# Will this change to a Trainium2 kernel pass its check?

The kernel runs 4 model parts in a row (moonenc, mixerb, ret350, qwenmoe) on the 8 cores of one Trainium2 chip. It is written with Tile and Bass and kept as a source tree under src/, which a build step joins into one file. The check builds it, runs it in the instruction-level simulator with the race detector on, and compares the outputs with a reference. The source before the change passes.

## The change

~~~diff
--- a/src/common/stream.py
+++ b/src/common/stream.py
@@ -2,7 +2,10 @@
 RING = 16
 def ring(tc):
     return [tc.alloc_semaphore(f"ring{i}") for i in range(RING)]
-def pieces(whole, src, n=1):
+def pieces(whole, src, n=1, columns=0):
+    if columns:
+        cols = [slice(c, c + columns) for c in range(0, whole.shape[2], columns)]
+        return [(whole, whole[:, :, c], src[:, :, c]) for c in cols]
     w = whole.shape[1] // n
     return [(whole, whole[:, w * i : w * i + w], src[:, w * i : w * i + w]) for i in range(n)]
 def issue(k, engine, loads, first, after=None):
--- a/src/mixerb/load.py
+++ b/src/mixerb/load.py
@@ -22,8 +22,8 @@
         rows = ins["mixerb_w_tu0"][first : first + 8 * n, :].rearrange("(r t) f -> t r f", t=n)
         out.append((t["w_tu0"], t["w_tu0"][at : at + n], rows))
     out.append((t["td_raw"], t["td_raw"], ins["mixerb_w_td0"].rearrange("(b p) n -> p b n", p=128)))
-    for n, parts in (("c0up", 6), ("c0down", 4)):
-        out += stream.pieces(t["w_" + n], ins["mixerb_w_" + n].rearrange("(b p) n -> p b n", p=128), parts)
+    up, down = (ins["mixerb_w_" + n].rearrange("(b p) n -> p b n", p=128) for n in ("c0up", "c0down"))
+    out += stream.pieces(t["w_c0up"], up, columns=512) + stream.pieces(t["w_c0down"], down, 4)
     return out
 def owner_order(k, t):
     for at, n, first in SEGMENTS:
--- a/src/moonenc/load.py
+++ b/src/moonenc/load.py
@@ -8,7 +8,8 @@
 def weights(k, w, i):
     out = []
     for n, rows in (("w_k", KB), ("w_q", KB), ("w_v", KB), ("w_o", KB), ("w_up", KB), ("w_down", 128)):
-        out += stream.pieces(w[n], k.ins["moonenc_" + n][i].rearrange("(b p) n -> p b n", p=rows))
+        src = k.ins["moonenc_" + n][i].rearrange("(b p) n -> p b n", p=rows)
+        out += stream.pieces(w[n], src, columns=416)
     return out
 def gains(k, engine, t):
     with k.nc.allow_non_contiguous_dma(reason="gains as columns, once"):
--- a/src/ret350/load.py
+++ b/src/ret350/load.py
@@ -17,7 +17,7 @@
     out = []
     for n in names:
         src = k.ins["ret350_" + n].rearrange("(b p) n -> p b n", p=128)
-        out += stream.pieces(t["r" + n], src, {"w_up": 2, "w_down": 4}.get(n, 1))
+        out += stream.pieces(t["r" + n], src, 4 if n == "w_down" else 1, 512 if n == "w_up" else 0)
     return out
 def turns(k, t):
     nc, a, half = k.nc, k.arena, k.half
--- a/src/schedule.py
+++ b/src/schedule.py
@@ -62,7 +62,7 @@
         ret350_load.fade(k, rt, (2,))
         tables.load(k, ACT.Gelu_apprx_tanh)
         warm.run(k, 12, 3)
-        stream.issue(k, nc.sync, l1, 6, after="heads0")
+        stream.issue(k, nc.sync, l1, 9, after="heads0")
         mixerb_load.small(k, mx)
         qwenmoe_load.small(k, qw)
         moonenc.finish(k, me, layers[0], 0, me["x"], me["x"])
@@ -71,19 +71,19 @@
         moonenc.tokens_out(k, me, layers[1], 1)
         ret350_load.fade(k, rt, (3,))
         warm.run(k, 14, 3)
-        stream.issue(k, nc.sync, lm[0:6], 12, after="qkv1")
+        stream.issue(k, nc.sync, lm[0:6], 18, after="qkv1")
         moonenc.heads_out(k, me, layers[1], 1)
         tables.load(k, ACT.Gelu_apprx_tanh)
         ret350_load.turns(k, rt)
         warm.run(k, 10, 3)
-        stream.issue(k, nc.sync, lm[6:12], 18, after="heads1")
+        stream.issue(k, nc.sync, lm[6:12], 24, after="heads1")
         moonenc.finish(k, me, layers[1], 1, mx["xm"], mx["xm"][:, 0:416])
         mixerb.rows_out(k, mx)
         ret350_load.pick_rows(k, rt)
         mixerb.prepare(k, mx)
         warm.run(k, 33, 3)
         mixerb.channels_out(k, mx)
-        stream.issue(k, nc.sync, lm[12:] + lr[0:5], 24, after="chans")
+        stream.issue(k, nc.sync, lm[12:] + lr[0:5], 30, after="chans")
         qwenmoe_load.tables(k, qw)
         warm.run(k, 18, 3)
         mixerb.up(k, mx)
@@ -93,13 +93,13 @@
         mixerb.flip(k, mx)
         ret350_load.fold_rows(k, k.ticks[0], rt, ("w_v", "w_g"))
         warm.run(k, 20, 3)
-        stream.issue(k, nc.sync, lr[5:10], 31, after="hr")
+        stream.issue(k, nc.sync, lr[5:12], 37, after="hr")
         ret350.retain(k, rt)
         warm.run(k, 17, 0)
-        stream.issue(k, nc.sync, lr[10:], 36, after="po1")
-        stream.issue(k, nc.sync, qwenmoe_load.weight(k, qw, "w_k", "raw"), 37)
-        stream.issue(k, nc.sync, qwenmoe_load.weight(k, qw, "w_q", "raw_q"), 38)
-        stream.issue(k, nc.sync, qwenmoe_load.weight(k, qw, "w_v", "raw_v"), 39)
+        stream.issue(k, nc.sync, lr[12:], 44, after="po1")
+        stream.issue(k, nc.sync, qwenmoe_load.weight(k, qw, "w_k", "raw"), 45)
+        stream.issue(k, nc.sync, qwenmoe_load.weight(k, qw, "w_q", "raw_q"), 46)
+        stream.issue(k, nc.sync, qwenmoe_load.weight(k, qw, "w_v", "raw_v"), 47)
         ret350.up(k, rt, mx["y1T"])
         tables.load(k, ACT.Exp)
         y0 = exchange.rows_to_rank0(k, "y0", 0, mx["xm"][:, 0:416], k.outs[0], own)
@@ -109,7 +109,7 @@
         ret350.down(k, rt)
         qwenmoe.rows_out(k, qw, rt["y2T"])
         ret350.flip(k, rt)
-        stream.issue(k, nc.sync, qwenmoe_load.weight(k, qw, "w_o", "qw_o"), 40, after="n")
+        stream.issue(k, nc.sync, qwenmoe_load.weight(k, qw, "w_o", "qw_o"), 48, after="n")
         warm.run(k, 20, 3)
         qwenmoe_load.fold_q(k, k.ticks[0], qw)
         exchange.store(k, [y0, y1])
~~~

## Review

The change splits weight loads by column and shifts the ring indices in src/schedule.py. This read is to find out how src/common/stream.py assigns ring semaphores, and which waits guard their reuse.

~~~text
$ cat -n src/common/stream.py | sed -n '1,60p'
1	from concourse import mybir
2	RING = 16
3	def ring(tc):
4	    return [tc.alloc_semaphore(f"ring{i}") for i in range(RING)]
5	def pieces(whole, src, n=1):
6	    w = whole.shape[1] // n
7	    return [(whole, whole[:, w * i : w * i + w], src[:, w * i : w * i + w]) for i in range(n)]
8	def issue(k, engine, loads, first, after=None):
9	    at = 0
10	    while at < len(loads):
11	        n = at + 1
12	        while n < len(loads) and loads[n][0] is loads[at][0]:
13	            n += 1
14	        done = {(k.ring[(first + i) % RING], 16): [loads[at][0]] for i in range(at, n)}
15	        with k.tc.tile_critical(name=f"load{first + at}", done=done) as section:
16	            for i in range(at, n):
17	                engine.dma_start(out=loads[i][1], in_=loads[i][2]).then_inc(k.ring[(first + i) % RING], 16)
18	        if after is not None and at == 0:
19	            sync = mybir.DependencyInfo(mybir.DependencyClass.Sync, mybir.DependencyReason.DATA)
20	            k.tc.add_manual_dep(section, k.landed[after].ins.name, sync, reason="the exchange goes first")
21	        at = n
~~~

The result shows ring slot (first + i) modulo 16, increment 16 per load, and a done map keyed by (semaphore, 16) per tile. This read asks which order and indices src/schedule.py gives the issues of l0 and l1.

~~~text
$ cat -n src/schedule.py | sed -n '1,70p'
1	from src.common import arena, consts, exchange, stream, tables, ticks, warm
2	from src.common.types import ACT, BF16
3	from src.mixerb import load as mixerb_load
4	from src.mixerb import plan as mixerb_plan
5	from src.mixerb import run as mixerb
6	from src.moonenc import config as moonenc_config
7	from src.moonenc import load as moonenc_load
8	from src.moonenc import plan as moonenc_plan
9	from src.moonenc import run as moonenc
10	from src.qwenmoe import load as qwenmoe_load
11	from src.qwenmoe import plan as qwenmoe_plan
12	from src.qwenmoe import run as qwenmoe
13	from src.ret350 import config as ret350_config
14	from src.ret350 import load as ret350_load
15	from src.ret350 import plan as ret350_plan
16	from src.ret350 import run as ret350
17	class Kernel:
18	    def __init__(self, tc, ins, outs):
19	        self.tc, self.nc, self.ins, self.outs = tc, tc.nc, ins, outs
20	        self.arena = arena.Arena(self.nc)
21	        self.c = self.arena.pack(arena.CONST, arena.SMALL_MOONENC, consts.plan())
22	        self.warm = tc.alloc_semaphore("warm")
23	        self.landed, self.credits = {}, {}
24	        self.ticks, self.ring = ticks.alloc(tc), stream.ring(tc)
25	        self.rows = exchange.ring_of_rows(self.nc)
26	        self.res = self.nc.dram_tensor("res", [8, 32, 1024], BF16)[:, :, :]
27	def run(tc, ins, outs):
28	    k = Kernel(tc, ins, outs)
29	    me, layers = moonenc_plan.place(k.arena)
30	    mx, rt, qw = mixerb_plan.place(k.arena), ret350_plan.place(k.arena), qwenmoe_plan.place(k.arena)
31	    landing = [w[n] for w in layers for n in ("qkv_all", "mix_all")] + [mx["h_all"], mx["z_all"], rt["hr_all"], rt["po0_all"], rt["po1_all"]]
32	    landing += [qw["n_all"], qw["mix0_all"], qw["mix1_all"], qw["y3_0_all"], qw["y3_1_all"], k.res, *k.rows]
33	    with tc.manual_schedule(), exchange.enter(tc, landing) as k.cc:
34	        nc, own = k.nc, moonenc_config.SEGMENTS
35	        l0, l1 = (moonenc_load.weights(k, w, i) for i, w in enumerate(layers))
36	        lm = mixerb_load.weights(k, mx)
37	        lr = ret350_load.weights(k, rt, ("w_k", "w_q", "w_v", "w_g", "w_o", "w_up", "w_down"))
38	        nc.vector.memset(k.c["first"], 0.0)
39	        tables.load(k, ACT.Exp)
40	        k.pid = nc.sync.partition_id()
41	        moonenc_load.tokens(k, nc.sync, k.pid, me["x16"], "moonenc_x")
42	        ret350_load.decay(k, nc.scalar, rt)
43	        moonenc_load.gains(k, nc.scalar, me)
44	        stream.issue(k, nc.sync, l0[0:3], 0)
45	        moonenc_load.turns(k, nc.scalar, me)
46	        consts.build(nc, k.c)
47	        ret350_load.iotas(k, rt)
48	        consts.build_late(nc, k.c)
49	        warm.run(k, 14, 3)
50	        moonenc.start(k, me)
51	        k.half = nc.vector.partition_id() % 2
52	        ret350_load.gaps(k, rt)
53	        ret350_load.fade(k, rt, (0,))
54	        moonenc.tokens_out(k, me, layers[0], 0)
55	        moonenc_load.tables(k, me)
56	        ret350_load.fade(k, rt, (1,))
57	        warm.run(k, 14, 3)
58	        stream.issue(k, nc.sync, l0[3:], 3, after="qkv0")
59	        moonenc_load.biases(k, me)
60	        ret350_load.small(k, rt)
61	        moonenc.heads_out(k, me, layers[0], 0)
62	        ret350_load.fade(k, rt, (2,))
63	        tables.load(k, ACT.Gelu_apprx_tanh)
64	        warm.run(k, 12, 3)
65	        stream.issue(k, nc.sync, l1, 6, after="heads0")
66	        mixerb_load.small(k, mx)
67	        qwenmoe_load.small(k, qw)
68	        moonenc.finish(k, me, layers[0], 0, me["x"], me["x"])
69	        tables.load(k, ACT.Exp)
70	        moonenc.normed_rows(k, me, 0, 1)
~~~

Lines 44, 58 and 65 issue l0[0:3] at 0, l0[3:] at 3 and l1 at 6, before the change. Hazards: piece counts against the new starts, a semaphore slot reused before its waits, bytes left unwritten, columns past a row end, and per-piece waits that a reader may miss. This read asks how many loads src/mixerb/load.py places before c0up in lm, so that the slices lm[0:6], lm[6:12] and lm[12:] can be counted.

~~~text
$ cat -n src/mixerb/load.py | sed -n '1,60p'
1	from concourse import bass
2	from src.common import stream
3	from src.mixerb.config import OWN, WIDTH
4	from src.moonenc.config import SEGMENTS
5	def small(k, t):
6	    nc, ins = k.nc, k.ins
7	    for n in ("g_t0", "b_t0"):
8	        row = ins["mixerb_" + n].rearrange("(o n) -> o n", o=1)
9	        nc.sync.dma_start(out=t[n], in_=row.to_broadcast([OWN, WIDTH]))
10	    nc.sync.dma_start(out=t["b_tu0"], in_=ins["mixerb_b_tu0"].rearrange("(m p) -> m p", p=128))
11	    with nc.allow_non_contiguous_dma(reason="columns, once"):
12	        for n in ("g_c0", "b_c0"):
13	            nc.sync.dma_start(out=t[n], in_=ins["mixerb_" + n].rearrange("(b p) -> p b", p=128))
14	    nc.sync.dma_start(out=t["b_c0up"], in_=ins["mixerb_b_c0up"].rearrange("(m p) -> m p", p=128))
15	    nc.sync.dma_start(out=t["b_c0down"], in_=ins["mixerb_b_c0down"].rearrange("(o n) -> o n", o=1))
16	    for at, n, first in SEGMENTS:
17	        b = ins["mixerb_b_td0"].rearrange("(n o) -> n o", o=1)[bass.ds(first + k.pid * n, n), :]
18	        nc.sync.dma_start(out=t["b_td16"][at : at + n, :], in_=b)
19	def weights(k, t):
20	    ins, out = k.ins, []
21	    for at, n, first in SEGMENTS:
22	        rows = ins["mixerb_w_tu0"][first : first + 8 * n, :].rearrange("(r t) f -> t r f", t=n)
23	        out.append((t["w_tu0"], t["w_tu0"][at : at + n], rows))
24	    out.append((t["td_raw"], t["td_raw"], ins["mixerb_w_td0"].rearrange("(b p) n -> p b n", p=128)))
25	    for n, parts in (("c0up", 6), ("c0down", 4)):
26	        out += stream.pieces(t["w_" + n], ins["mixerb_w_" + n].rearrange("(b p) n -> p b n", p=128), parts)
27	    return out
28	def owner_order(k, t):
29	    for at, n, first in SEGMENTS:
30	        src = t["td_raw"][:, :, first : first + 8 * n].rearrange("p b (r t) -> p b r t", t=n)
31	        k.nc.gpsimd.tensor_copy(t["w_td0"][:, :, :, at : at + n], src)
~~~

lm holds one load per SEGMENTS entry, one td_raw, and the pieces. This grep asks for the numeric sizes in moonenc, which decide the piece counts.

~~~text
$ grep -rnE '^(FF|FB|NB|KB|WIDTH|SEGMENTS|OWN|TB|TF|CH|HIDDEN|V|QK|RB|TOKENS|Q|CHUNKS|BLOCK|HEAD|HEADS|ROT|HALF|F)\b.*=|, .*= |SLOT_|SLAB|SPARE|ret350 =|^[A-Z_0-9]+ = ' src/moonenc/config.py
1:TOKENS = 640
2:WIDTH = 416
3:HEADS = 8
4:HEAD = 52
5:ROT = 32
6:BLOCK = 160
7:FF = 1664
8:EPS = 1e-05
9:SCALE = 0.138675049
10:OWN = 80
11:KB = 104
12:NB = 4
13:FB = 13
14:CHUNKS = 5
15:SEGMENTS = [(0, 32, 128), (32, 32, 384), (64, 16, 0)]
16:SPLIT = {}
~~~

This grep asks for the mixerb sizes.

~~~text
$ grep -rnE = src/mixerb/config.py
1:TOKENS = 640
2:WIDTH = 768
3:FIRST = 416
4:OWN = 80
5:CH = 96
6:TF = 384
7:TB = 3
8:FF = 3072
9:FB = 24
10:NB = 6
11:EPS = 1e-06
12:GROUPS = [(0, 6), (6, 12), (12, 18), (18, 24)]
13:SPLIT = {}
~~~

This grep asks for the ret350 sizes.

~~~text
$ grep -rnE = src/ret350/config.py
1:TOKENS = 512
2:WIDTH = 1024
3:FIRST = 768
4:OWN = 64
5:QK = 256
6:HALF = 128
7:V = 512
8:Q = 256
9:RB = 8
10:NB = 6
11:FF = 2048
12:FB = 16
13:EPS_RMS = 1e-06
14:EPS_LN = 1e-05
15:K_SCALE = 0.0625
16:SEGMENTS = [(0, 32, 0), (32, 32, 256)]
17:_HEAD = ("core_a", "core_b")
18:SPLIT = {
~~~

This grep asks for the lines of src that read the tiles loaded by pieces, or that pass a tile to a critical section, in the moonenc folder.

~~~text
$ grep -rnE 'w\["w_|w_up|w_down|tile_critical|w_o"|w_k|w_q|w_v' src/moonenc
src/moonenc/output.py:9:    with k.tc.tile_critical(name="output", done=done):
src/moonenc/output.py:15:            mm = nc.tensor.matmul(out, t["hT"][:, b, :], w["w_o"][:, b, :], start=b == 0, stop=b == NB - 1)
src/moonenc/output.py:20:        done[s.pe, 2] = [w["mix_all"], t["hT"], w["w_o"], k.c["ident"], a.pairs[1][:]]
src/moonenc/plan.py:5:    ("w_q", [KB, NB, WIDTH], BF16),
src/moonenc/plan.py:6:    ("w_k", [KB, NB, WIDTH], BF16),
src/moonenc/plan.py:7:    ("w_v", [KB, NB, WIDTH], BF16),
src/moonenc/plan.py:8:    ("w_o", [KB, NB, WIDTH], BF16),
src/moonenc/plan.py:9:    ("w_up", [KB, NB, FF], BF16),
src/moonenc/plan.py:10:    ("w_down", [128, FB, WIDTH], BF16),
src/moonenc/run.py:20:    with k.tc.tile_critical(name="head", done=done):
src/moonenc/normed.py:8:    with k.tc.tile_critical(name="normed", done=done):
src/moonenc/ffn.py:10:    with k.tc.tile_critical(name="ffn", done=done):
src/moonenc/ffn.py:17:                    lhs = w["w_up"][:, b, m * 128 : m * 128 + 128]
src/moonenc/ffn.py:28:                mm = nc.tensor.matmul(out, t["hid"][:, m, :], w["w_down"][:, m, :], start=False, stop=m == FB - 1)
src/moonenc/ffn.py:32:        done[s.pe, 3] = [t["hT"], w["w_up"], t["b_up"], k.c["pick"]]
src/moonenc/ffn.py:34:        done[s.pe, 4] = [t["hid"], w["w_down"], t["b_down"], k.c["ones"], *(p[:] for p in a.pairs[1:4])]
src/moonenc/load.py:10:    for n, rows in (("w_k", KB), ("w_q", KB), ("w_v", KB), ("w_o", KB), ("w_up", KB), ("w_down", 128)):
src/moonenc/qkv.py:5:    banks = {"w_k": a.bank(1, 0), "w_q": a.bank(1, 1), "w_v": a.bank(2, 0)}
src/moonenc/qkv.py:6:    out = {n: t["qkv"][:, :, HEAD * i : HEAD * i + HEAD] for i, n in enumerate(("w_q", "w_k", "w_v"))}
src/moonenc/qkv.py:8:    with k.tc.tile_critical(name="qkv", done=done):
src/moonenc/qkv.py:15:        nc.vector.tensor_copy(out["w_k"], by_head(banks["w_k"])).then_inc(s.dve, 1)
src/moonenc/qkv.py:17:        nc.scalar.copy(out["w_q"], by_head(banks["w_q"])).then_inc(s.act, 1)
src/moonenc/qkv.py:19:        nc.vector.tensor_copy(out["w_v"], by_head(banks["w_v"])).then_inc(s.dve, 1)
src/moonenc/qkv.py:20:        done[s.pe, 3] = [t["hT"], w["w_q"], w["w_k"], w["w_v"], k.c["ones"], *(a.pairs[i][:] for i in (1, 2, 3))]
~~~

This grep asks for the readers of mixerb w_c0up and w_c0down.

~~~text
$ grep -rnE 'w_c0|tile_critical|td_raw|w_tu0|done' src/mixerb
src/mixerb/tokens.py:6:    done = {}
src/mixerb/tokens.py:7:    with k.tc.tile_critical(name="mixer_tokens", done=done):
src/mixerb/tokens.py:13:                mm = nc.tensor.matmul(out, t["w_tu0"][:, r, m * 128 : m * 128 + 128], t["h_all"][:, r, :], start=False, stop=r == 7)
src/mixerb/tokens.py:29:        done[s.pe, 3] = [t["b_tu0"], t["w_tu0"], t["h_all"], k.c["ident"]]
src/mixerb/tokens.py:30:        done[s.act, 3] = [t["u"], a.pairs[0][:], a.pairs[2][:]]
src/mixerb/tokens.py:31:        done[s.pe, 5] = [t["u"], t["w_td0"], *(p[:] for p in a.pairs[0:3])]
src/mixerb/tokens.py:32:        done[s.dve, 1] = [t["z"], a.pairs[1][:]]
src/mixerb/tokens.py:33:        done[s.act, 4] = [t["z"], a.pairs[1][:]]
src/mixerb/rows.py:7:    done = {}
src/mixerb/rows.py:8:    with k.tc.tile_critical(name="mixer_rows", done=done):
src/mixerb/rows.py:18:        done[s.pool, 1] = [k.c["mv"], k.c["minus_half"]]
src/mixerb/rows.py:19:        done[s.dve, 7] = [t["xm"], k.c["stats"], k.c["mv"], t["part"], t["hm"], t["g_t0"], t["b_t0"]]
src/mixerb/plan.py:17:    ("w_tu0", [OWN, 8, TF], BF16),
src/mixerb/plan.py:19:    ("w_c0up", [128, NB, FF], BF16),
src/mixerb/plan.py:42:    t |= a.pack(arena.SPARE + 5632, arena.LAND, [("td_raw", [128, TB, 8 * OWN], BF16)])
src/mixerb/plan.py:43:    t |= a.pack(arena.SLOT_A, arena.SLOT_B, [("w_c0down", [128, FB, WIDTH], BF16)])
src/mixerb/channels.py:8:    done = {}
src/mixerb/channels.py:9:    with k.tc.tile_critical(name="mixer_normed", done=done):
src/mixerb/channels.py:27:        done[s.dve, 9] = [t["z_all"], t["b_td0"], t["xm"], x2, k.c["stats"], k.c["mv"], t["hm2"], t["hmT"], t["gb32"], a.pairs[0][:]]
src/mixerb/channels.py:28:        done[s.act, 3] = [t["hmT"], t["gb32"], a.pairs[0][:]]
src/mixerb/channels.py:29:        done[s.pool, 1] = [k.c["mv"], k.c["minus_half"]]
src/mixerb/channels.py:30:        done[s.pe, 2] = [t["hm2"], k.c["ident"], k.c["ones"], a.pairs[0][:], a.pairs[2][:]]
src/mixerb/channels.py:34:    done = {}
src/mixerb/channels.py:35:    with k.tc.tile_critical(name="mixer_up", done=done):
src/mixerb/channels.py:46:                    lhs = t["w_c0up"][:, b, m * 128 : m * 128 + 128]
src/mixerb/channels.py:52:        done[s.pe, 4] = [t["hmT"], t["w_c0up"], t["b_c0up"], k.c["pick"], k.c["ones"], a.pairs[1][:], a.pairs[2][:]]
src/mixerb/channels.py:53:        done[s.act, 4] = [t["mhid"], a.pairs[1][:], a.pairs[2][:]]
src/mixerb/channels.py:54:        done[s.dve, 2] = [t["x2"], t["x2a"], t["x2b"]]
src/mixerb/channels.py:60:    done = {}
src/mixerb/channels.py:61:    with k.tc.tile_critical(name="mixer_down", done=done):
src/mixerb/channels.py:69:                lhs, rhs = t["w_c0down"][:, m, b * 128 : b * 128 + 128], t["mhid"][:, m // 6, m % 6]
src/mixerb/channels.py:76:        done[s.pe, 1] = [*(t[n] for n in ("mhid", "w_c0down", "x2a", "x2b", "b_c0down")), k.c["ident"], k.c["ones"], a.pairs[3][:]]
src/mixerb/channels.py:77:        done[s.dve, 1] = [t["y1T"], a.pairs[3][:]]
src/mixerb/channels.py:78:        done[s.act, 1] = [t["y1T"], a.pairs[3][:]]
src/mixerb/channels.py:82:    done = {}
src/mixerb/channels.py:83:    with k.tc.tile_critical(name="mixer_flip", done=done):
src/mixerb/channels.py:89:        done[s.pe, 1] = [t["y1T"], k.c["ident"], a.pairs[1][:]]
src/mixerb/channels.py:90:        done[s.act, 1] = [t["y1"], a.pairs[1][:]]
src/mixerb/load.py:22:        rows = ins["mixerb_w_tu0"][first : first + 8 * n, :].rearrange("(r t) f -> t r f", t=n)
src/mixerb/load.py:23:        out.append((t["w_tu0"], t["w_tu0"][at : at + n], rows))
(42 lines in all)
~~~

The lines show that src/moonenc/ffn.py line 17, src/mixerb/channels.py line 46 and its line 69 take slices of 128 columns of the weights; the done lines of their files list the weight tiles whole. This grep asks which pages in docs explain done and tile_critical semaphores.

~~~text
$ grep -rnE 'done=|tile_critical' docs
(library or docs, not printed)
~~~

The grep in docs pointed to docs/trainium-docs/programming-models/02-tile.md lines 118 to 160. Moonenc w_up is listed whole in done at ffn.py line 32, and mixer_up lists w_c0up whole at line 52. What does that page say about shared semaphores and tiles under several keys?

~~~text
$ cat -n docs/trainium-docs/programming-models/02-tile.md | sed -n '118,165p'
(library or docs, not printed)
~~~

For sections with done=, the page says that a listed semaphore is not incremented by its own core before the section that used it last has reached its full count, that a tile listed under more than one key counts as finished once every one of those keys is reached, and that Tile keeps the semaphore's count until the context closes. This grep asks how the ret350 up section reads rw_up and lists it in done.

~~~text
$ grep -rnE 'rw_up|rw_down|"raw|"qw_o|rtmp' src
src/qwenmoe/output.py:17:                    mm = nc.tensor.matmul(ps, lhs, t["qw_o"][:, HEADS * r + h, :], start=h == 0 and r == 0, stop=h == 1 and r == 7)
src/qwenmoe/output.py:23:        done[s.pe, 2] = [t["mix0_all"], t["mix1_all"], t["qw_o"], a.pairs[0][:]]
src/qwenmoe/project.py:28:                mm = nc.tensor.matmul(ps, t["hv"][:, b, u * 128 : u * 128 + 128], t["raw_v"][:, b, :], start=False, stop=b == 2 * NB - 1)
src/qwenmoe/project.py:34:        done[s.pe, 4] = [*(t[n] for n in ("wf_k", "wf_q", "raw_v", "nk", "hv", "b_v")), k.c["ones"], *(a.pairs[i][:] for i in (1, 2, 3))]
src/qwenmoe/plan.py:50:    t |= a.pack(tail, arena.SLAB, [("raw", [128, *RAW], BF16), ("wf_k", [128, NB, COLS], BF16)])
src/qwenmoe/plan.py:53:    on = [("raw_q", [128, *RAW], BF16), ("raw_v", [128, *RAW], BF16), ("qw_o", [128, *RAW], BF16)]
src/qwenmoe/load.py:41:    blocks, tensors = folds(t, "k", "raw")
src/qwenmoe/load.py:44:    blocks, tensors = folds(t, "q", "raw_q")
src/schedule.py:100:        stream.issue(k, nc.sync, qwenmoe_load.weight(k, qw, "w_k", "raw"), 37)
src/schedule.py:101:        stream.issue(k, nc.sync, qwenmoe_load.weight(k, qw, "w_q", "raw_q"), 38)
src/schedule.py:102:        stream.issue(k, nc.sync, qwenmoe_load.weight(k, qw, "w_v", "raw_v"), 39)
src/schedule.py:112:        stream.issue(k, nc.sync, qwenmoe_load.weight(k, qw, "w_o", "qw_o"), 40, after="n")
src/ret350/plan.py:76:    t |= a.pack(arena.SLOT_C, arena.SLAB, [("rw_up", [128, RB, FF], BF16)])
src/ret350/plan.py:77:    t |= a.pack(arena.SLOT_A, arena.SLOT_B, [("rw_down", [128, FB, WIDTH], BF16)])
src/ret350/plan.py:80:    t |= a.pack(arena.WORK, arena.WORK + 4608, [("rtmp", [128, 2, V], F32)])
src/ret350/ffn.py:45:                    lhs = t["rw_up"][:, b, m * 128 : m * 128 + 128]
src/ret350/ffn.py:54:        done[s.pe, 5] = [y1T, *(t[n] for n in ("sel", "po0_all", "po1_all", "sq", "col", "hrT", "rw_up")), *(k.c[n] for n in ("ident", "ones", "ones32")), *(a.pairs[i][:] for i in (1, 2, 3))]
src/ret350/ffn.py:62:                lhs = t["rw_down"][:, m, b * 128 : b * 128 + 128]
src/ret350/ffn.py:68:        done[s.pe, 1] = [t["rhid"], t["rw_down"], k.arena.pairs[3][:]]
src/ret350/load.py:74:        fold.on_dve(k, s, "ret_fold_" + n, blocks, t["rtmp"], [w, t["rtmp"], t["rg_f"]])
~~~

The last lines show that a slice of rw_up is taken at src/ret350/ffn.py line 45 and that the tile is listed whole at line 54. The sizes give counts: 1664 / 416 = 4 pieces for moonenc w_up, 3072 / 512 = 6 for c0up, 2048 / 512 = 4 for ret350 w_up. The starts 9, 18, 24, 30, 37, 44 to 48 then fit the list lengths 9, 9, 14 and 13. Does the changed kernel pass?

## Verdict

1. The change cuts moonenc w_up into 1664/416 = 4 column pieces, mixerb w_c0up into 3072/512 = 6, and ret350 rw_up into 2048/512 = 4. Moonenc weights of width 416 stay one piece.
2. Coverage and counts: the widths divide exactly. Layer lists have 5 + 4 = 9 loads, lm has 3 + 1 + 6 + 4 = 14, lr has 5 + 4 + 4 = 13. Starts 0, 3, 9, 18, 24, 30, 37, 44 to 48 and slices 5:12 and 12: leave no gap. Closed.
3. Ring reuse: src/common/stream.py line 14 lists each slot in done. By 02-tile.md line 157, for sections with done=, a listed semaphore is not incremented by its own core before the section that used it last has reached its full count, and Tile keeps its count until the context closes. Loads 16 apart were issued earlier on nc.sync, so that wait points backward: no semaphore race and no new cycle. Closed.
4. Readers: slices of 128 columns are taken at moonenc/ffn.py line 17, channels.py line 46 and ret350/ffn.py line 45, and the tiles are listed whole in done. When later code depends on what the body of a section with done= did with a listed tile, Tile has that code wait for the tile's value (line 153), and a tile listed under more than one key needs all of them (line 147). Closed.
5. Heaviest risk: concurrent column DMAs interleave in one tile. Their bytes are disjoint, but a detector that used bounding ranges would report a race; the lines read do not decide it. Open, likely harmless.

Forecast: passes.

## The check

~~~text
tile_stack_moonenc_mixerb_ret350_qwenmoe.py: 46 modules, 1733 lines
Relative error of output 0 in the simulator: 4.243e-03
Relative error of output 1 in the simulator: 5.078e-03
Relative error of output 2 in the simulator: 7.352e-03
Relative error of output 3 in the simulator: 8.113e-03
1 passed
~~~

## What the pass rests on

The changed kernel passed, with relative errors of 4.243e-03 to 8.113e-03; the pass does not show why. The count of column pieces per section rises from one to four for moonenc w_up, so the tile's listing under each ring key in src/common/stream.py line 14 of the old file is the chosen guard. What does the check report when the tile stands under the first key of its section alone?

The done map lists the loaded tile under the ring key of each piece, so a later reader waits until each column piece has landed. Under the first key alone, a reader such as one that uses the w_up slice taken at src/moonenc/ffn.py line 17 waits for the first column piece and for none of the other three by its done entry. The other DMA writes are then likely unordered with the matmul reads, and the race detector should report a data race (RaceCondition) in the run.

~~~diff
--- a/src/common/stream.py
+++ b/src/common/stream.py
@@ -14,7 +14,7 @@
         n = at + 1
         while n < len(loads) and loads[n][0] is loads[at][0]:
             n += 1
-        done = {(k.ring[(first + i) % RING], 16): [loads[at][0]] for i in range(at, n)}
+        done = {(k.ring[(first + i) % RING], 16): [loads[at][0]] if i == at else [] for i in range(at, n)}
         with k.tc.tile_critical(name=f"load{first + at}", done=done) as section:
             for i in range(at, n):
                 engine.dma_start(out=loads[i][1], in_=loads[i][2]).then_inc(k.ring[(first + i) % RING], 16)
~~~

The build likely accepts the patch and the run fails with a data race, RaceCondition, between a DMA of a later piece, likely of moonenc w_up, and a PE matmul that reads the tile.

~~~text
tile_stack_moonenc_mixerb_ret350_qwenmoe.py: 46 modules, 1733 lines
E   concourse.bass_interp.WorkerRaceCondition: Worker process crashed during simulation: 1 (exit code 1), 2 (exit code 1), 3 (exit code 1), 4 (exit code 1), 5 (exit code 1), 6 (exit code 1), 8 (exit code 1)
E   Worker 1 raised bass_rust.RaceCondition: Single-core race (core 0)
E   READ(timed_kernel/w_up1_138) without proper synchronization with prior op WRITE(timed_kernel/w_up1_138) that updates ring14 to 16, but this READ only waited on ring14 >= 0. The prior op is SDMA packets on HWDGE queue of SP (qSPDynamicHW) engines 0,1,2,3,4,5,6,7,8,9,10,11,12 (#23 on engine 0).
E   Prior Instruction I-652 :  SP DMACopy out=[dt.bfloat16@timed_kernel/w_up1_138_set+416:[[6656, 104], [1664, 4], [1, 416]]] in=[dt.bfloat16@moonenc_w_up_set+692640:[[1664, 104], [173056, 4], [1, 416]]] queue=qSPDynamicHW mode=Copy oob_is_err=True cce_op=AluOpType.bypass single_packet=False ant_dge_precooked=True  update:S[ring14]+=16 layer=timed_kernel
E   Current Instruction I-1189 :  PE Matmult out=[dt.float32@pair1_set+240:[[1024, 128], [1, 80]]] in=[dt.bfloat16@timed_kernel/hT_113_set:[[512, 104], [1, 80]], dt.bfloat16@timed_kernel/w_up1_138_set+384:[[6656, 104], [1, 128]]] start_tensor_calc=False stop_tensor_calc=False tile_size=(128, 128) tile_position=(0, 0)  layer=timed_kernel
E   Prior WRITE AP: PhysicalAccessPattern(ap=[[6656, 104], [1664, 4], [1, 416]], offset=416, dtype=dt.bfloat16, dynamic_ap_info=None, memref='timed_kernel/w_up1_138', memsetref='timed_kernel/w_up1_138_set', shape_register=None, bass_ap=None)
E   Current READ AP: PhysicalAccessPattern(ap=[[6656, 104], [1, 128]], offset=384, dtype=dt.bfloat16, dynamic_ap_info=None, memref='timed_kernel/w_up1_138', memsetref='timed_kernel/w_up1_138_set', shape_register=None, bass_ap=None)
E   Shadow view of prior WRITE:330
E   Shadow view of current READ:534
E   Prior Instruction Traceback:
E     File "test_sim_stack_moonenc_mixerb_ret350_qwenmoe.py", line 1161, in test_tile_stack_moonenc_mixerb_ret350_qwenmoe
E       _rtest()
E     File "test_sim_stack_moonenc_mixerb_ret350_qwenmoe.py", line 867, in test_tile_stack_moonenc_mixerb_ret350_qwenmoe
E       _ret = tile_stack_moonenc_mixerb_ret350_qwenmoe_kernel(tc, ins, outs)
E     File "src/main.py:8, in tile_stack_moonenc_mixerb_ret350_qwenmoe_kernel
E       schedule__run(tc, ins, outs)
E     File "src/schedule.py:65, in schedule__run
E       common_stream__issue(k, nc.sync, l1, 9, after="heads0")
E     File "src/common/stream.py:20, in common_stream__issue
E       engine.dma_start(out=loads[i][1], in_=loads[i][2]).then_inc(k.ring[(first + i) % common_stream__RING], 16)
E   Current Instruction Traceback:
E     File "test_sim_stack_moonenc_mixerb_ret350_qwenmoe.py", line 1161, in test_tile_stack_moonenc_mixerb_ret350_qwenmoe
E       _rtest()
E     File "test_sim_stack_moonenc_mixerb_ret350_qwenmoe.py", line 867, in test_tile_stack_moonenc_mixerb_ret350_qwenmoe
E       _ret = tile_stack_moonenc_mixerb_ret350_qwenmoe_kernel(tc, ins, outs)
E     File "src/main.py:8, in tile_stack_moonenc_mixerb_ret350_qwenmoe_kernel
E       schedule__run(tc, ins, outs)
E     File "src/schedule.py:80, in schedule__run
E       moonenc_run__finish(k, me, layers[1], 1, mx["xm"], mx["xm"][:, 0:416])
E     File "src/moonenc/run.py:28, in moonenc_run__finish
E       moonenc_ffn__run(k, k.ticks[2], t, w, i, whole, to)
E     File "src/moonenc/ffn.py:19, in moonenc_ffn__run
E       mm = nc.tensor.matmul(cols, lhs, t["hT"][:, b, 0:moonenc_config__OWN], start=False, stop=b == moonenc_config__NB - 1, skip_group_check=True)
E   caused by RuntimeError: in instruction I-1189: OpDebugInfo(OpDebugInfoData { op_name: None, tensorizer_id: None, filename: Some("tile_stack_moonenc_mixerb_ret350_qwenmoe.py"), lineno: Some(665), bass_funcname: Some("moonenc_ffn__run"), kernel_name: Some("test_tile_stack_moonenc_mixerb_ret350_qwenmoe:timed_kernel"), 
E   (The other workers' errors are in this exception's `raised`, and on stderr.)
1 failed
~~~

## Why

In src/common/stream.py, `issue` lists the loaded tile in `done` under the ring semaphore of each piece in its section. For a section with `done`, 02-tile.md counts a tile listed under more than one key as finished once every one of those keys is reached. With the tile under each section's first key alone, the run failed with RaceCondition: for w_up1, the matmul at src/moonenc/ffn.py line 19, reading columns 384 to 511, had waited only on ring14 >= 0, while the DMA of columns 416 to 831 brings ring14 to 16. The runs do not isolate the ring starts, slot reuse, w_c0up or rw_up.

Before and after the change, the check passed with each tile that `issue` loads listed under the semaphores of all its section's DMAs; with the first semaphore alone, the run of the changed kernel raced.

Read before the verdict: src/common/stream.py:1-60, src/schedule.py:1-70, src/mixerb/load.py:1-60, docs/trainium-docs/programming-models/02-tile.md:118-165.
